# Will this change to a Trainium2 kernel pass its check?

The kernel runs 3 model parts in a row (ast, sdxl, stablelm) on the 8 cores of one Trainium2 chip. It is written with Tile and Bass and kept as a source tree under src/, which a build step joins into one file. The check builds it, runs it in the instruction-level simulator with the race detector on, and compares the outputs with a reference. The source before the change passes.

## The change

~~~diff
--- a/src/ast/attention.py
+++ b/src/ast/attention.py
@@ -17,7 +17,7 @@
     bias, banks = p.wide_of("b_o", i), k.arena.banks[4:6]
     seeds = [seed(k, bank, bias[:, at : at + n], (0, p.x[:, at : at + n])) for (_, _, at, n), bank in zip(PIECES, banks)]
     k.stream.ahead = 4
-    k.stream.window(19, (k.pe, k.pe.at))
+    k.stream.window((19, 22)[i], (k.pe, k.pe.at))
     filler()
     project(k, p, f"ast{i}_o", p.mix_in, PIECES, banks, seeds, HEADS.phases(p.got), meanwhile)
 
--- a/src/ast/layer.py
+++ b/src/ast/layer.py
@@ -46,7 +46,7 @@
         if i == 0:
             mlp(k, p, i, False, warm, clear_rest)
         else:
-            mlp(k, p, i, True, warm, lambda: memory.send(k, sdxl, far=True), between={OWN_BLOCKS - 1: lambda: [stage() for stage in stages[3:]]})
+            mlp(k, p, i, True, warm, between={OWN_BLOCKS - 1: lambda: [stage() for stage in stages[3:]]})
 def gather(k, p, y0_all):
     tally, mark = p.x_mark
     tally.wait(k.nc.gpsimd, mark)
--- a/src/common/arena.py
+++ b/src/common/arena.py
@@ -45,9 +45,10 @@
     h_flat=(39680, 7680),
     sdxl_hTq=(54528, 7680),
     scratch=(30336, 2304),
-    KTc=(33280, 2560),
-    Vs=(27776, 2560),
-    Vc=(35840, 3840),
+    KV=(33280, 5120),
+    keys=(57600, 2560),
+    KTc=(30336, 2560),
+    Vc=(43520, 3840),
     mem=(57600, 4096),
     q2=(7680, 3840),
     PTc=(39680, 3840),
--- a/src/sdxl/cross_attention.py
+++ b/src/sdxl/cross_attention.py
@@ -41,6 +41,7 @@
     bank.claim(nc.tensor)
     for j in range(4):
         pair, side = 2 * n + j // 2, j % 2
+        k.act.wait(nc.tensor, p.keys_mark)
         ins = nc.tensor.matmul(bank.ap[:OWN, j * MEM : (j + 1) * MEM], lhsT=p.q2[:, pair, side, :], rhs=p.KTc[:, pair, :], start=True, stop=True)
     k.pe.wait(nc.vector, k.pe.tick(ins))
     src = bank.ap[:OWN].rearrange("t (j m) -> t j m", j=4)
--- a/src/sdxl/layer.py
+++ b/src/sdxl/layer.py
@@ -12,6 +12,7 @@
 def rest(k, p, y0, after_share, steps, meanwhile):
     p.load_wide(k, ("b_co", "b_down"))
     memory.clear_q2(k, p)
+    memory.turn_keys(k, p)
     out(k, p, y0)
     cross(k, p)
     mlp(k, p, after_share, steps, meanwhile)
--- a/src/sdxl/memory.py
+++ b/src/sdxl/memory.py
@@ -1,16 +1,17 @@
-from src.common.dims import BF16, CORES, DIE, HEAD, P
-from src.sdxl.config import MEM, MEM_CHUNKS, OWN_KV
+from src.common.dims import BF16, HEAD, P
+from src.sdxl.config import CHUNKS, MEM, MEM_CHUNKS, OWN_KV
 def constants(k, p):
     nc = k.nc
     def pool(emit):
         k.pool.wait(nc.gpsimd, k.pool.at)
         k.pool.tick(emit())
-    pool(lambda: nc.gpsimd.memset(p.Vc[:, :, HEAD], 1.0))
     pool(lambda: nc.gpsimd.memset(p.nmcT[:], 0.0))
     pool(lambda: nc.gpsimd.tensor_copy(p.onehot[:], k.ident[:, 0:4].unsqueeze(2).to_broadcast([P, 4, P])))
 def clear_q2(k, p):
     nc = k.nc
     k.pe.wait(nc.gpsimd, k.pe.at)
+    k.pool.wait(nc.gpsimd, k.pool.at)
+    p.ones_mark = k.pool.tick(nc.gpsimd.memset(p.Vc[:, :, HEAD:], 1.0))
     for side, rows in ((0, slice(HEAD, P)), (1, slice(0, HEAD))):
         k.pool.wait(nc.gpsimd, k.pool.at)
         k.pool.tick(nc.gpsimd.memset(p.q2[rows, :, side, :], 0.0))
@@ -30,61 +31,56 @@
         bank.give(k.act)
     p.memT_mark = k.act.at
 def make(k, p, stages):
-    stages[0]()
-    keys(k, p)
-    stages[1]()
-    values(k, p)
+    bank = k.arena.banks[0]
+    k.act.wait(k.nc.tensor, p.memT_mark)
+    bank.claim(k.nc.tensor)
+    for n, key in enumerate(("ck", "cv")):
+        stages[n]()
+        m = own(k, p, f"sdxl_{key}", bank.ap[:, n * OWN_KV : (n + 1) * OWN_KV])
+    k.pe.wait(k.nc.scalar, m)
+    p.own_mark = k.act.tick(k.nc.scalar.copy(p.kv_own[:], bank.ap[:, : 2 * OWN_KV]))
+    bank.give(k.act)
     stages[2]()
-def keys(k, p):
-    nc, bank = k.nc, k.arena.banks[0]
-    w = k.stream.use("sdxl_ck")
-    k.act.wait(nc.tensor, p.memT_mark)
-    bank.claim(nc.tensor)
-    for rows, col in ((P, 0), (OWN_KV - P, P)):
-        for c in range(MEM_CHUNKS):
-            ins = nc.tensor.matmul(
-                bank.ap[:rows, col : col + MEM], lhsT=w[:, c, col : col + rows], rhs=p.memT[:, c, :], start=c == 0, stop=c == MEM_CHUNKS - 1
-            )
+def own(k, p, name, out):
+    w = k.stream.use(name)
+    for c in range(MEM_CHUNKS):
+        ins = k.nc.tensor.matmul(out, lhsT=p.memT[:, c, :], rhs=w[:, c, :], start=c == 0, stop=c == MEM_CHUNKS - 1)
     m = k.pe.tick(ins)
-    k.stream.release("sdxl_ck", m)
-    k.pe.wait(nc.scalar, m)
-    k.act.tick(nc.scalar.copy(p.k_own[:, 0, :], bank.ap[:, :MEM]))
-    k.act.tick(nc.scalar.copy(p.k_own[: OWN_KV - P, 1, :], bank.ap[: OWN_KV - P, MEM : 2 * MEM]))
-    bank.give(k.act)
-def values(k, p):
-    nc, bank = k.nc, k.arena.banks[1]
-    w = k.stream.use("sdxl_cv")
-    bank.claim(nc.tensor)
-    for c in range(MEM_CHUNKS):
-        ins = nc.tensor.matmul(bank.ap[:, :OWN_KV], lhsT=p.memT[:, c, :], rhs=w[:, c, :], start=c == 0, stop=c == MEM_CHUNKS - 1)
-    m = k.pe.tick(ins)
-    k.stream.release("sdxl_cv", m)
-    k.pe.wait(nc.scalar, m)
-    k.act.tick(nc.scalar.copy(p.v_own[:], bank.ap[:, :OWN_KV]))
-    bank.give(k.act)
-    p.v_own_mark = k.act.at
-def send(k, p, far):
-    k.act.wait(k.nc.gpsimd, p.v_own_mark)
-    k.exchange.send("memory", lambda me, to: key_moves(p, me) + value_moves(p, me), distances=range(DIE, CORES) if far else range(DIE))
-    if not far:
-        p.got["memory"] = k.exchange.got("memory")
-def cuts(start, count, *steps):
-    edges = {0, count}
-    for origin, step in steps:
-        edges |= {e for e in range(1, count) if (start + e - origin) % step == 0}
-    edges = sorted(edges)
-    return [(a, b - a) for a, b in zip(edges, edges[1:])]
-def key_moves(p, me):
-    out, first = [], OWN_KV * me
-    for s, n in cuts(first, OWN_KV, (0, P), (first, P)):
-        g = first + s
-        out.append((p.k_own[s % P : s % P + n, s // P, :], p.KTc[g % P : g % P + n, g // P, :]))
-    return out
-def value_moves(p, me):
-    return [(p.v_own[:], p.Vs[:, OWN_KV * me : OWN_KV * (me + 1)])]
+    k.stream.release(name, m)
+    return m
+def send(k, p):
+    k.act.wait(k.nc.gpsimd, p.own_mark)
+    k.exchange.send("memory", lambda me, to: [(p.kv_own[:], p.KV[:, me, :])])
+    p.got["memory"] = k.exchange.got("memory")
+def turn_keys(k, p):
+    nc, banks = k.nc, k.arena.banks[6:8]
+    tally, mark = p.got["memory"]
+    tally.wait(nc.vector, mark)
+    k.pe.wait(nc.vector, p.h_pair_read[1])
+    k.dve.wait(nc.tensor, k.dve.tick(nc.vector.tensor_copy(p.keys[:].rearrange("m (r c) -> m r c", c=OWN_KV), p.KV[:, :, :OWN_KV])))
+    half = CHUNKS // 2
+    for n, bank in enumerate(banks):
+        bank.claim(nc.tensor)
+        out = bank.ap.bitcast(BF16)
+        for j in range(half):
+            c = half * n + j
+            ins = nc.tensor.transpose(out[:, j * MEM : (j + 1) * MEM], p.keys[:, c * P : (c + 1) * P], k.ident[:])
+        k.pe.wait(nc.scalar, k.pe.tick(ins))
+        k.act.tick(nc.scalar.copy(p.KTc[:, half * n : half * (n + 1), :].rearrange("p c m -> p (c m)"), out[:, : half * MEM]))
+        bank.give(k.act)
+    p.keys_mark = k.act.at
 def spread_values(k, p):
     tally, mark = p.got["memory"]
-    for eng in (k.nc.vector, k.nc.tensor):
-        tally.wait(eng, mark)
-    p.spread = k.dve.tick(k.nc.vector.tensor_copy(p.Vc[:, :, :HEAD], p.Vs[:].rearrange("m (h e) -> m h e", e=HEAD)))
+    tally.wait(k.nc.vector, mark)
+    k.pool.wait(k.nc.vector, p.ones_mark)
+    src = p.KV[:].rearrange("m (q s) x -> m q s x", s=2)
+    dst = p.Vc[:].rearrange("m (q h) e -> m q h e", h=5)
+    part = HEAD // 2
+    for side in range(2):
+        first = OWN_KV + side * part
+        whole = src[:, :, side, first : first + 2 * HEAD].rearrange("m q (h e) -> m q h e", e=HEAD)
+        k.dve.tick(k.nc.vector.tensor_copy(dst[:, :, 3 * side : 3 * side + 2, :HEAD], whole))
+        rest = OWN_KV + (1 - side) * 2 * HEAD
+        k.dve.tick(k.nc.vector.tensor_copy(dst[:, :, 2, side * part : (side + 1) * part], src[:, :, side, rest : rest + part]))
+    p.spread = k.dve.at
 
--- a/src/sdxl/plan.py
+++ b/src/sdxl/plan.py
@@ -1,6 +1,6 @@
 from src.common.arena import KEPT, KEPT_PLAN, SHARED, SHARED_PLAN
 from src.common.consts import Columns
-from src.common.dims import BF16, DIE, F32, HEAD, OWN, P, UNIT
+from src.common.dims import BF16, CORES, DIE, F32, HEAD, OWN, P, UNIT
 from src.common.heads import HeadRows
 from src.common.stream import Entry, Grouped, Side, rows
 from src.common.tally import Slot
@@ -39,10 +39,10 @@
         self.mixT = a.shared("mixT", [P, 3 * UNIT], BF16, tag="sdxl_mixT")
         self.mem = a.shared("mem", [MEM, MEM_CHUNKS * P], BF16)
         self.memT = a.kept("memT", [P, MEM_CHUNKS, MEM], BF16)
-        self.k_own = a.kept("kvc", [P, 2, MEM], BF16, tag="k_own")
-        self.v_own = a.put("v_own", [MEM, OWN_KV], BF16, KEPT + KEPT_PLAN["kvc"][0] + 512)
+        self.kv_own = a.kept("kvc", [MEM, 2 * OWN_KV], BF16, tag="kv_own")
+        self.KV = a.shared("KV", [MEM, CORES, 2 * OWN_KV], BF16)
+        self.keys = a.shared("keys", [MEM, WIDTH], BF16)
         self.KTc = a.shared("KTc", [P, CHUNKS, MEM], BF16)
-        self.Vs = a.shared("Vs", [MEM, WIDTH], BF16)
         self.Vc = a.shared("Vc", [MEM, 2 * CHUNKS, HEAD + 2], BF16)
         self.onehot = a.kept("onehot", [P, 4, P], BF16)
         self.q2 = a.shared("q2", [P, CHUNKS, 2, OWN], BF16)
--- a/src/sdxl/self_attention.py
+++ b/src/sdxl/self_attention.py
@@ -16,7 +16,7 @@
         again=2,
     )
     share(k, p, norm, y0, lambda: k.warm(11, k.arena.banks[1]), buffer=p.hTq)
-    memory.send(k, p, far=False)
+    memory.send(k, p)
     k.warm(1, k.arena.banks[5])
     kqv(k, p, Split("sdxl", HEADS, CHUNKS, BANKS, START, LATER))
 def out(k, p, y0):
~~~

## Review

The diff moves KTc and Vc in the shared arena, adds KV and keys there, drops Vs and rewrites src/sdxl/memory.py. From the first arena hunk: where do the shared ranges lie, and which names overlap the new ranges?

~~~text
$ cat -n src/common/arena.py | sed -n '1,80p'
1	from src.common.dims import BANK, BF16, F32, P
2	from src.common.tally import Slot
3	RING = 91 * 1024
4	KEPT = RING
5	KEPT_PLAN = dict(
6	    ident=(0, 256),
7	    cols=(256, 1024),
8	    wide=(1280, 9216),
9	    x=(10496, 5120),
10	    memT=(15616, 4096),
11	    b_down=(15616, 2560),
12	    xn=(20736, 2560),
13	    hT=(23296, 1920),
14	    mix_in=(25216, 1920),
15	    stats=(27136, 192),
16	    small=(27328, 64),
17	    nm2=(27392, 64),
18	    nmb=(27456, 64),
19	    recs=(27520, 64),
20	    onehot=(27584, 1024),
21	    nmc=(28608, 64),
22	    nmcT=(28672, 1152),
23	    kvc=(29824, 832),
24	    lm_tables=(30656, 512),
25	    lm_cos=(31168, 384),
26	    lm_sin=(31840, 384),
27	    lm_masks=(32512, 512),
28	    idle=(33024, 1024),
29	    lm_shift=(34048, 32),
30	    token=(34112, 64),
31	    ones=(34176, 192),
32	)
33	KEPT_BYTES = 34368
34	SHARED = KEPT + KEPT_BYTES
35	SHARED_PLAN = dict(
36	    Q=(0, 3840),
37	    K=(3840, 7680),
38	    V=(11520, 3968),
39	    PT0=(15488, 4608),
40	    PT1=(20096, 4608),
41	    mixT=(24704, 2304),
42	    mixn0=(27008, 384),
43	    mixn1=(27392, 384),
44	    ast_hT=(49920, 4608),
45	    h_flat=(39680, 7680),
46	    sdxl_hTq=(54528, 7680),
47	    scratch=(30336, 2304),
48	    KTc=(33280, 2560),
49	    Vs=(27776, 2560),
50	    Vc=(35840, 3840),
51	    mem=(57600, 4096),
52	    q2=(7680, 3840),
53	    PTc=(39680, 3840),
54	    mix_tok=(27904, 2560),
55	    hT_all=(49920, 7680),
56	    sdxl_part=(21760, 7680),
57	    ast_hid=(39680, 4608),
58	    ast_part=(44288, 1536),
59	    ast_sums=(62208, 1536),
60	    sums_in=(39680, 10240),
61	    hid=(57600, 7680),
62	    act0=(65280, 768),
63	    act1=(66048, 768),
64	    lm_hT=(0, 3840),
65	    lm_xres=(3840, 2048),
66	    lm_K=(5888, 3072),
67	    lm_V=(8960, 2112),
68	    lm_K_far=(11520, 3072),
69	    lm_V_far=(14592, 2112),
70	    lm_Q=(16704, 3072),
71	    lm_wv=(29440, 10240),
72	    lm_cos0=(39680, 384),
73	    lm_cos1=(40064, 384),
74	    lm_sin0=(40448, 384),
75	    lm_sin1=(40832, 384),
76	    lm_PT0=(42752, 1344),
77	    lm_PT1=(44096, 1344),
78	    lm_mixT=(45440, 1536),
79	    lm_y=(46976, 2048),
80	    lm_mix_all=(49920, 6144),
~~~

The ranges up to arena.py:80 are printed: new KTc (30336 to 32896) overlaps scratch, lm_wv and 128 bytes of mix_tok (27904 to 30464); new Vc (43520 to 47360) overlaps h_flat, ast_hid, ast_part, sums_in, lm_PT0, lm_PT1, lm_mixT and lm_y; keys (57600 to 60160) overlaps sdxl_hTq, mem and hid; KV (33280 to 38400) overlaps lm_wv. From the diff's plan hunk: which tiles does the sdxl plan allocate there?

~~~text
$ cat -n src/sdxl/plan.py | sed -n '1,80p'
1	from src.common.arena import KEPT, KEPT_PLAN, SHARED, SHARED_PLAN
2	from src.common.consts import Columns
3	from src.common.dims import BF16, DIE, F32, HEAD, OWN, P, UNIT
4	from src.common.heads import HeadRows
5	from src.common.stream import Entry, Grouped, Side, rows
6	from src.common.tally import Slot
7	from src.sdxl.config import CHUNKS, HEADS, MEM, MEM_CHUNKS, OWN_BLOCKS, OWN_KV, WIDTH
8	COLUMN_KEYS = ("g_a", "b_a", "g_c", "b_c", "g_m", "b_m", "b_gate", "b_up")
9	WIDE_KEYS = ("b_o", "b_co", "b_down")
10	def halves(k, key):
11	    w = k.ins[f"sdxl_w_{key}"]
12	    return [Entry(f"sdxl_{key}{i}", CHUNKS, rows(w, 0, CHUNKS, 640 * i, 640)) for i in range(2)]
13	def memory_weights(k):
14	    return [Entry(f"sdxl_{key}", MEM_CHUNKS, Grouped(k.ins[f"sdxl_w_{key}"], MEM_CHUNKS)) for key in ("ck", "cv")]
15	def weights(k):
16	    k_q_v = [rows(k.ins[f"sdxl_w_{key}"], 0, CHUNKS) for key in "kqv"]
17	    out = [Entry("sdxl_kq", CHUNKS, *k_q_v[:2]), Entry("sdxl_v", CHUNKS, k_q_v[2])]
18	    out += [Entry(f"sdxl_o{i}", CHUNKS, HeadRows(k.ins["sdxl_w_o"], HEADS, 640 * i, 640)) for i in range(2)]
19	    for key in ("cq", "co"):
20	        out += halves(k, key)
21	    for i in range(2):
22	        for key in ("gate", "up"):
23	            out.append(Entry(f"sdxl_{key}{i}", CHUNKS, rows(k.ins[f"sdxl_w_{key}"], 0, CHUNKS, 640 * i, 640)))
24	    out += [Entry(f"sdxl_down{i}", 5, rows(k.ins["sdxl_w_down"], 5 * i, 5)) for i in range(2)]
25	    return out
26	class Plan:
27	    def __init__(self, k, ast):
28	        a = k.arena
29	        self.got = ast.got
30	        self.cols = self.columns(k)
31	        self.x = a.kept("x", [OWN, WIDTH], F32, tag="sdxl_x")
32	        self.y1 = a.kept("x", [OWN, WIDTH], BF16, tag="sdxl_y1")
33	        self.wide = a.kept("wide", [1, len(WIDE_KEYS) - 1, WIDTH], BF16, tag="sdxl_wide")
34	        self.b_down = a.kept("b_down", [1, WIDTH], BF16)
35	        self.hTq, self.h_pair_read = a.shared("sdxl_hTq", [P, DIE, CHUNKS, OWN], BF16), None
36	        self.h_flat = a.shared("h_flat", [P, CHUNKS, UNIT], BF16, tag="sdxl_h_flat")
37	        self.Q, self.K, self.V, self.PT, self.mixn, self.mix_in = ast.Q, ast.K, ast.V, ast.PT, ast.mixn, ast.mix_in
38	        self.maxima = ast.maxima
39	        self.mixT = a.shared("mixT", [P, 3 * UNIT], BF16, tag="sdxl_mixT")
40	        self.mem = a.shared("mem", [MEM, MEM_CHUNKS * P], BF16)
41	        self.memT = a.kept("memT", [P, MEM_CHUNKS, MEM], BF16)
42	        self.k_own = a.kept("kvc", [P, 2, MEM], BF16, tag="k_own")
43	        self.v_own = a.put("v_own", [MEM, OWN_KV], BF16, KEPT + KEPT_PLAN["kvc"][0] + 512)
44	        self.KTc = a.shared("KTc", [P, CHUNKS, MEM], BF16)
45	        self.Vs = a.shared("Vs", [MEM, WIDTH], BF16)
46	        self.Vc = a.shared("Vc", [MEM, 2 * CHUNKS, HEAD + 2], BF16)
47	        self.onehot = a.kept("onehot", [P, 4, P], BF16)
48	        self.q2 = a.shared("q2", [P, CHUNKS, 2, OWN], BF16)
49	        self.nmc = a.kept("nmc", [OWN, 2 * CHUNKS], BF16)
50	        self.nmcT = a.kept("nmcT", [P, 3, 2 * OWN], BF16)
51	        self.PTc = a.shared("PTc", [P, 2 * CHUNKS, OWN], BF16)
52	        self.mix_tok = a.shared("mix_tok", [OWN, 2 * CHUNKS, HEAD], BF16)
53	        self.rec = a.kept("stats", [OWN, 2 * CHUNKS], F32, tag="sdxl_rec")
54	        self.hT_all = a.shared("hT_all", [P, 4, CHUNKS, OWN], BF16)
55	        self.acts = [Slot(a.shared(f"act{i}", [P, UNIT], BF16)[:]) for i in range(2)]
56	        self.hid = a.shared("hid", [P, OWN_BLOCKS, 4 * OWN], BF16)
57	        self.part = a.shared("sdxl_part", [P, 3, WIDTH], BF16)
58	        self.sums_in = a.shared("sums_in", [OWN, 4, WIDTH], BF16)
59	    def wide_of(self, key):
60	        return self.b_down[:] if key == "b_down" else self.wide[:, WIDE_KEYS.index(key), :]
61	    def columns(self, k):
62	        parts = [(key, k.ins[f"sdxl_{key}"][:]) for key in COLUMN_KEYS]
63	        return Columns(k, "sdxl", KEPT + KEPT_PLAN["cols"][0] + 480, parts, SHARED + SHARED_PLAN["scratch"][0] + 512)
64	    def memory_items(self, k):
65	        return [
66	            Side("mem", lambda: k.side("mem", self.mem[:], k.ins["sdxl_mem"][:, :]), 4096),
67	            *memory_weights(k),
68	        ]
69	    def load_wide(self, k, keys):
70	        k.dve.wait(k.nc.sync, k.dve.at)
71	        for key in keys:
72	            k.side(f"sdxl_{key}", self.wide_of(key), k.ins[f"sdxl_{key}"][:].rearrange("(o n) -> o n", o=1))
~~~

From the names in the arena hunk and the overlapping entries: where over the whole of src are scratch, mix_tok, h_flat, sums_in, lm_wv, hTq, h_pair_read and the memory tally used?

~~~text
$ grep -rnE 'scratch|mix_tok|h_flat|sums_in|lm_wv|p\.wv\b|hTq|h_pair_read|"memory"|memory\.' src
src/sdxl/self_attention.py:18:    share(k, p, norm, y0, lambda: k.warm(11, k.arena.banks[1]), buffer=p.hTq)
src/sdxl/self_attention.py:19:    memory.send(k, p, far=False)
src/sdxl/layer.py:14:    memory.clear_q2(k, p)
src/sdxl/mlp.py:17:        lands_on=("k0", "k", "v", *HEADS.arrivals(), "memory", "past"),
src/sdxl/mlp.py:79:    moves = [(p.part[q : q + n, chunk, :], p.sums_in[row : row + n, slot, :]) for row, n, chunk, q in runs]
src/sdxl/mlp.py:97:            ins = accumulate(k, bank, cols, [(k.ident[:OWN, :OWN], p.sums_in[:, slot, part] if slot else p.part[:OWN, 0, part])])
src/sdxl/plan.py:35:        self.hTq, self.h_pair_read = a.shared("sdxl_hTq", [P, DIE, CHUNKS, OWN], BF16), None
src/sdxl/plan.py:36:        self.h_flat = a.shared("h_flat", [P, CHUNKS, UNIT], BF16, tag="sdxl_h_flat")
src/sdxl/plan.py:52:        self.mix_tok = a.shared("mix_tok", [OWN, 2 * CHUNKS, HEAD], BF16)
src/sdxl/plan.py:58:        self.sums_in = a.shared("sums_in", [OWN, 4, WIDTH], BF16)
src/sdxl/plan.py:63:        return Columns(k, "sdxl", KEPT + KEPT_PLAN["cols"][0] + 480, parts, SHARED + SHARED_PLAN["scratch"][0] + 512)
src/sdxl/memory.py:68:    k.exchange.send("memory", lambda me, to: key_moves(p, me) + value_moves(p, me), distances=range(DIE, CORES) if far else range(DIE))
src/sdxl/memory.py:70:        p.got["memory"] = k.exchange.got("memory")
src/sdxl/memory.py:86:    tally, mark = p.got["memory"]
src/sdxl/cross_attention.py:13:    memory.spread_values(k, p)
src/sdxl/cross_attention.py:96:    wide, dst = rec.unsqueeze(3).to_broadcast([OWN, n, 4, HEAD]), p.mix_tok[:, heads, :].rearrange("t (b j) e -> t b j e", b=n)
src/sdxl/cross_attention.py:108:        src = p.mix_tok[:, 2 * (first + j) : 2 * (first + j) + 2, :].rearrange("t h e -> t (h e)")
src/schedule.py:44:            memory.constants(k, s)
src/common/arena.py:45:    h_flat=(39680, 7680),
src/common/arena.py:46:    sdxl_hTq=(54528, 7680),
src/common/arena.py:47:    scratch=(30336, 2304),
src/common/arena.py:54:    mix_tok=(27904, 2560),
src/common/arena.py:60:    sums_in=(39680, 10240),
src/common/arena.py:71:    lm_wv=(29440, 10240),
src/common/mlp.py:20:        if p.h_pair_read:
src/common/mlp.py:21:            p.h_pair_read[0].wait(eng, p.h_pair_read[1])
src/common/mlp.py:108:    p.h_pair_read = (k.pe, k.pe.at)
src/common/qkv.py:62:            ins = T.matmul(bank.ap[:, :OWN], lhsT=w[:, b * P : (b + 1) * P], rhs=p.hTq[:, 0, c, :], start=n == 0, stop=n == last)
src/common/qkv.py:67:    p.flat_marks[slot] = k.dve.tick(k.nc.vector.tensor_copy(p.h_flat[:, :, slot * OWN : (slot + 1) * OWN], p.hTq[:, slot]))
src/common/qkv.py:73:        ins = k.nc.tensor.matmul(out, lhsT=w[:, c, b * P : (b + 1) * P], rhs=p.hTq[:, a:z, c, :], start=c == 0, stop=c == s.chunks - 1)
src/common/qkv.py:103:            self.p.h_pair_read = (self.k.pe, self.k.pe.at)
src/common/qkv.py:120:            h = p.h_flat[:, c, n * P : (n + 1) * P]
src/ast/layer.py:32:            qkv(k, p, i, x, warm, dict(pair_a=lambda: memory.turn(k, sdxl)))
src/ast/layer.py:43:            out(k, p, i, lambda: memory.make(k, sdxl, stages[:3]))
src/ast/layer.py:49:            mlp(k, p, i, True, warm, lambda: memory.send(k, sdxl, far=True), between={OWN_BLOCKS - 1: lambda: [stage() for stage in stages[3:]]})
src/ast/mlp.py:65:    ex.send("sum", lambda me, to: [(flat(p.part[:]), flat(p.sums_in[:]))], distances=(1,))
src/ast/mlp.py:82:            ins = nc.tensor.matmul(out, lhsT=p.sums_in[:, c, :], rhs=k.ident[:], start=False, stop=True, skip_group_check=True)
src/ast/plan.py:46:    return Columns(k, "ast", KEPT + KEPT_PLAN["cols"][0] + 96, parts, SHARED + SHARED_PLAN["scratch"][0] + 256)
src/ast/plan.py:64:        self.hTq = self.hT_all = a.shared("ast_hT", [P, DIE, CHUNKS, OWN], BF16)
src/ast/plan.py:65:        self.h_flat = a.shared("h_flat", [P, CHUNKS, UNIT], BF16, tag="ast_h_flat")
(49 lines in all)
~~~

sdxl_hTq, h_flat, mix_tok, KV and keys are all live tiles of src/sdxl/plan.py; columns stages at scratch plus 512. Hazards named: (a) keys over hTq, mem and hid; (b) KTc over mix_tok; (c) Vc over h_flat and sums_in; (d) remote landings on KV; (e) wait counts; (f) window and block order. From the cross_attention hunk: in what order are KTc and q2 accessed?

~~~text
$ cat -n src/sdxl/cross_attention.py | sed -n '1,80p'
1	from src.common.dims import ACTF, ALU, AXIS, BF16, HEAD, OWN, P, SCALE
2	from src.common.norm import layer_norm
3	from src.common.residual import project, seed
4	from src.sdxl import memory
5	from src.sdxl.config import CHUNKS, EPS, HEADS, MEM, NORM_BANKS, PIECES
6	GROUPS = ((0, 4), (4, 4), (8, 2))
7	V_COLS = HEAD + 1
8	def queries(k, p, between):
9	    nc, cols = k.nc, p.cols
10	    g, b = (lambda c: cols.get("g_c", c)), (lambda c: cols.get("b_c", c))
11	    ready = layer_norm(k, p.x, EPS, NORM_BANKS, g, b, filler=lambda: k.warm(9, k.arena.banks[5]))
12	    k.warm(1, k.arena.banks[5])
13	    memory.spread_values(k, p)
14	    for half, bank in enumerate(k.arena.banks[0:2]):
15	        w = k.stream.use(f"sdxl_cq{half}")
16	        bank.claim(nc.tensor)
17	        for n, (c, tally, mark) in enumerate(ready):
18	            tally.wait(nc.tensor, mark)
19	            if (half, n) == (1, CHUNKS // 2):
20	                between()
21	            for j in range(5):
22	                out, lhsT = bank.ap[:, j * OWN : (j + 1) * OWN], w[:, c, j * P : (j + 1) * P]
23	                ins = nc.tensor.matmul(out, lhsT=lhsT, rhs=k.norm.hT[:, c, :], start=(n, j) == (0, 0), stop=n == CHUNKS - 1, skip_group_check=True)
24	        m = k.pe.tick(ins)
25	        k.stream.release(f"sdxl_cq{half}", m)
26	        src = bank.ap[:, : 5 * OWN].rearrange("p (j n) -> p j n", j=5)
27	        for side, (eng, tally) in enumerate(((nc.vector, k.dve), (nc.scalar, k.act))):
28	            rows = slice(side * HEAD, (side + 1) * HEAD)
29	            k.pe.wait(eng, m)
30	            dst = p.q2[rows, 5 * half : 5 * half + 5, side, :]
31	            p.q2_marks[half, side] = tally, tally.tick(nc.scalar.copy(dst, src[rows]) if side else nc.vector.tensor_copy(dst, src[rows]))
32	            bank.give(tally)
33	    k.norm.hT_free = [(k.pe, k.pe.at)]
34	def scores(k, p, n):
35	    nc = k.nc
36	    bank = k.arena.banks[(0, 6)[n % 2]]
37	    for half in range(1 if n < 2 else 2):
38	        for side in range(2):
39	            tally, mark = p.q2_marks[half, side]
40	            tally.wait(nc.tensor, mark)
41	    bank.claim(nc.tensor)
42	    for j in range(4):
43	        pair, side = 2 * n + j // 2, j % 2
44	        ins = nc.tensor.matmul(bank.ap[:OWN, j * MEM : (j + 1) * MEM], lhsT=p.q2[:, pair, side, :], rhs=p.KTc[:, pair, :], start=True, stop=True)
45	    k.pe.wait(nc.vector, k.pe.tick(ins))
46	    src = bank.ap[:OWN].rearrange("t (j m) -> t j m", j=4)
47	    k.dve.tick(nc.vector.tensor_reduce(p.nmc[:, 4 * n : 4 * n + 4], src, axis=AXIS.X, op=ALU.max, negate=True))
48	    bank.give(k.dve)
49	    return k.dve.at
50	def maxima(k, p, g, mark):
51	    nc, bank = k.nc, k.arena.banks[7]
52	    first, count = GROUPS[g]
53	    k.dve.wait(nc.tensor, mark)
54	    bank.claim(nc.tensor)
55	    out = bank.ap.bitcast(BF16)[:count, : 2 * OWN]
56	    for side in range(2):
57	        src = p.nmc[:, 2 * first + side : 2 * (first + count) : 2]
58	        ins = nc.tensor.transpose(out[:, side * OWN : (side + 1) * OWN], src, k.ident[:OWN, :OWN])
59	    k.pe.wait(nc.scalar, k.pe.tick(ins))
60	    k.act.tick(nc.scalar.copy(p.nmcT[:count, g, :], out))
61	    bank.give(k.act)
62	    return k.act.at
63	def probs(k, p, g, mark):
64	    nc = k.nc
65	    first, count = GROUPS[g]
66	    k.act.wait(nc.tensor, mark)
67	    marks = []
68	    for half in range(count // 2):
69	        bank = k.arena.banks[2 + half]
70	        bank.claim(nc.tensor)
71	        for j in range(2):
72	            pair = first + 2 * half + j
73	            out = bank.ap[:, j * 2 * OWN : (j + 1) * 2 * OWN]
74	            nc.tensor.matmul(out, lhsT=p.KTc[:, pair, :], rhs=p.q2[:, pair].rearrange("p s n -> p (s n)"), start=True, stop=False)
75	            ins = nc.tensor.matmul(out, lhsT=p.onehot[:, pair - first, :], rhs=p.nmcT[:, g, :], start=False, stop=True)
76	        k.pe.wait(nc.scalar, k.pe.tick(ins))
77	        dst = p.PTc[:, 2 * first + 4 * half : 2 * first + 4 * half + 4, :].rearrange("p h n -> p (h n)")
78	        marks.append(k.act.tick(nc.scalar.activation(dst, bank.ap[:, : 4 * OWN], ACTF.Exp, scale=SCALE)))
79	        bank.give(k.act)
80	    return marks
~~~

The grep showed src/common/mlp.py:20-21 waiting on h_pair_read, and 108 setting it. From those lines: what does the block code wait on before it writes the hidden tile?

~~~text
$ cat -n src/common/mlp.py | sed -n '1,80p'
1	from src.common.dims import ACTF, ALU, OWN, P
2	from src.common.norm import layer_norm
3	from src.common.residual import seed
4	class Norm:
5	    def __init__(self, eps, gain, shift, banks, groups, lands_on=(), **layer_norm):
6	        self.eps, self.gain, self.shift, self.banks = eps, gain, shift, banks
7	        self.groups, self.lands_on, self.layer_norm = groups, lands_on, layer_norm
8	class Mlp:
9	    def __init__(self, layer, chunks, blocks, gated, bias, wide, norm, entry, done, windows):
10	        self.layer, self.chunks, self.blocks, self.gated = layer, chunks, blocks, gated
11	        self.bias, self.wide, self.groups, self.norm, self.entry, self.done, self.windows = bias, wide, norm.groups, norm, entry, done, windows
12	        self.width = chunks * P
13	def share(k, p, c, x, filler=None, buffer=None):
14	    nc, ex = k.nc, k.exchange
15	    buffer = p.hT_all if buffer is None else buffer
16	    out = buffer[:, 0]
17	    for eng in (nc.vector, nc.scalar):
18	        for _, name in c.groups[1:]:
19	            ex.sent(name).wait(eng, ex.sent(name).at)
20	        if p.h_pair_read:
21	            p.h_pair_read[0].wait(eng, p.h_pair_read[1])
22	    p.h_ready = layer_norm(k, x, c.eps, c.banks, c.gain, c.shift, out=out, filler=filler, **c.layer_norm)
23	    for tally in (k.dve, k.act):
24	        tally.wait(nc.gpsimd, tally.at)
25	    if c.lands_on:
26	        ex.drain(*c.lands_on)
27	    src = out.rearrange("p c n -> p (c n)")
28	    to_slot = lambda me, to: [(src, buffer[:, me ^ to].rearrange("p c n -> p (c n)"))]
29	    for slots, name in c.groups[1:]:
30	        for slot in slots:
31	            ex.send(name, to_slot, distances=(slot,))
32	    for _, name in c.groups[1:]:
33	        p.got[name] = ex.got(name)
34	def seeds(k, p, c, pieces, banks):
35	    k.loaded(c.wide[0], k.nc.tensor)
36	    tally, mark = p.x_mark
37	    tally.wait(k.nc.vector, mark)
38	    return [seed(k, bank, c.wide[1][:, at : at + n], (0, p.x[:, at : at + n])) for (_, _, at, n), bank in zip(pieces, banks)]
39	def weights(k, c, name, m, j):
40	    entry, chunk, block = c.entry(name, m, j)
41	    return k.stream.use(entry)[:, chunk, block * P : (block + 1) * P]
42	def hidden(k, p, c, between={}):
43	    nc, banks = k.nc, k.arena.banks
44	    unit, p.hid_marks = 0, {}
45	    names = ("gate", "up") if c.gated else ("up",)
46	    k.warm(1, banks[5])
47	    together = {}
48	    first = [(m, i) for m in range(6 // len(names)) for i in range(len(names))]
49	    for n, (j, tally, mark) in enumerate(p.h_ready):
50	        tally.wait(nc.tensor, mark)
51	        for m, i in first:
52	            bank = banks[len(names) * m + i]
53	            if n == 0:
54	                bank.claim(nc.tensor)
55	            ins = nc.tensor.matmul(
56	                bank.ap[:, :OWN], lhsT=weights(k, c, names[i], m, j), rhs=p.hT_all[:, 0, j, :], start=n == 0, stop=n == len(p.h_ready) - 1
57	            )
58	            if n == len(p.h_ready) - 1:
59	                together[m, i] = k.pe.tick(ins)
60	    for slots, got in c.groups:
61	        if got:
62	            tally, mark = p.got[got]
63	            tally.wait(nc.tensor, mark)
64	        if c.windows.get(got):
65	            k.stream.window(c.windows[got], k.exchange.left(got))
66	        n = len(slots)
67	        cols = slice(slots[0] * OWN, (slots[-1] + 1) * OWN)
68	        for m in range(c.blocks):
69	            if unit in between:
70	                between[unit]()
71	            if unit in c.windows:
72	                k.stream.window(c.windows[unit], (k.pe, k.pe.at))
73	            out = p.hid[:, m, cols]
74	            for i, name in enumerate(names):
75	                bank = banks[(len(names) * unit + i) % 6]
76	                if slots == (0,) and (m, i) in together:
77	                    mark = together[m, i]
78	                else:
79	                    bank.claim(nc.tensor)
80	                    for j in range(c.chunks):
~~~

The grep pointed to src/sdxl/mlp.py:17, where the tally memory is in a list called lands_on, and to 79, where sums_in is a remote destination. This bears on hazards (c) and (d): which exchanges must have landed before the remote writes?

~~~text
$ cat -n src/sdxl/mlp.py | sed -n '1,80p'
1	from src.common.dims import OWN, P
2	from src.common.heads import token_runs
3	from src.common.mlp import Mlp, Norm, hid_ready, hidden, seeds, share
4	from src.common.residual import accumulate, settle
5	from src.sdxl.config import CHUNKS, EPS, HEADS, NORM_BANKS, OWN_BLOCKS, PIECES
6	EARLY = (29, 28, 27, 26)
7	ORDER = (2, 1, 0)
8	SEEDS = {10: (0, 1), 11: (2,), 12: (3,)}
9	def mlp(k, p, after_share, steps, meanwhile):
10	    cols = p.cols
11	    norm = Norm(
12	        EPS,
13	        lambda c: cols.get("g_m", c),
14	        lambda c: cols.get("b_m", c),
15	        NORM_BANKS,
16	        (((0,), None), ((1,), "pair"), ((2, 3), "die")),
17	        lands_on=("k0", "k", "v", *HEADS.arrivals(), "memory", "past"),
18	    )
19	    c = Mlp(
20	        "sdxl",
21	        CHUNKS,
22	        OWN_BLOCKS,
23	        gated=True,
24	        bias=lambda name, m: cols.get(f"b_{name}", m),
25	        wide=("sdxl_b_down", p.wide_of("b_down")),
26	        norm=norm,
27	        entry=lambda name, m, j: (f"sdxl_{name}{m // 5}", j, m % 5),
28	        done=lambda name, m: [f"sdxl_{name}{m // 5}"] if m % 5 == 4 else [],
29	        windows={"die": 34, 25: 25},
30	    )
31	    tally, mark = p.got["past"]
32	    tally.wait(k.nc.gpsimd, mark)
33	    k.stream.ahead = 4
34	    share(k, p, norm, p.x, lambda: k.warm(9, k.arena.banks[5]))
35	    after_share()
36	    early, rest = map(list, steps)
37	    hidden(k, p, c, {unit: lambda n=n: take(early, n) for n, unit in enumerate(EARLY)})
38	    k.stream.ahead = 5
39	    k.stream.window(17, (k.pe, k.pe.at))
40	    marks = partial(k, p, rest, lambda n: seeds(k, p, c, PIECES[n : n + 1], k.arena.banks[n : n + 1]))
41	    collect(k, p, marks, meanwhile)
42	def take(work, left):
43	    count = -(-len(work) // (left + 1))
44	    for step in work[:count]:
45	        step()
46	    del work[:count]
47	def partial(k, p, steps, seeds):
48	    nc, banks = k.nc, k.arena.banks
49	    n, marks, p.part_marks = 0, [], {}
50	    for tb in ORDER:
51	        for _, _, at, cols in PIECES:
52	            bank = banks[n % 6]
53	            bank.claim(nc.tensor)
54	            for m in range(OWN_BLOCKS):
55	                hid_ready(k, p, m)
56	                w = k.stream.use(f"sdxl_down{m // 5}")
57	                lhsT = p.hid[:, m, tb * P : (tb + 1) * P]
58	                ins = nc.tensor.matmul(bank.ap[:, :cols], lhsT=lhsT, rhs=w[:, m % 5, at : at + cols], start=m == 0, stop=m == OWN_BLOCKS - 1)
59	            eng, tally = ((nc.vector, k.dve), (nc.scalar, k.act))[n % 2]
60	            k.pe.wait(eng, k.pe.tick(ins))
61	            dst, src = p.part[:, tb, at : at + cols], bank.ap[:, :cols]
62	            tally.tick(nc.vector.tensor_copy(dst, src) if tally is k.dve else nc.scalar.copy(dst, src))
63	            bank.give(tally)
64	            p.part_marks[tb, at] = tally, tally.at
65	            n += 1
66	            for piece in SEEDS.get(n, ()):
67	                marks += seeds(piece)
68	            take(steps, max(0, 9 - n))
69	        for slot in (3, 2, 1):
70	            if OWN * slot // P == tb:
71	                for tally in (k.dve, k.act):
72	                    tally.wait(nc.gpsimd, tally.at)
73	                send_slot(k, p, slot)
74	    for i in range(2):
75	        k.stream.release(f"sdxl_down{i}")
76	    return marks
77	def send_slot(k, p, slot):
78	    runs = token_runs(0, at=OWN * slot)
79	    moves = [(p.part[q : q + n, chunk, :], p.sums_in[row : row + n, slot, :]) for row, n, chunk, q in runs]
80	    k.exchange.send("sums", lambda me, to: moves, distances=(slot,), ends=lambda d: f"sums{d}")
~~~

share waits h_pair_read for vector and scalar, then gpsimd drains tallies, memory among them; mlp.py:12-33 shows no wait on keys. The sums sends (hazard c) go out inside partial (69-73), after hidden's waits on pair and die. From the calls in the diff, where is the exchange code?

~~~text
$ grep -rnE 'def (send|got|sent|drain|left|mark|window|use|release|ahead|claim|give|wait|tick|mlp|project|out|rest|kqv|stages|lm_.*)\(|distances|\.drain\(|range\(CORES|"lm_wv|"past"|SLOTS|\.sent\(|stream\.window|banks\[(6|7)|BANKS =|START =|LATER =|PAIR_|start_kqv' src
src/sdxl/self_attention.py:22:def out(k, p, y0):
src/sdxl/self_attention.py:34:    k.stream.window(52, p.almost)
src/sdxl/self_attention.py:35:    ex.sent("y0").wait(nc.scalar, ex.sent("y0").at)
src/sdxl/config.py:8:NORM_BANKS = ((0, 3, False), (3, 5, True), (5, 8, False), (8, 10, True))
src/sdxl/config.py:9:Y0_BANKS = ((0, 2, False), (2, 3, True), (3, 4, False), (4, 6, True))
src/sdxl/config.py:12:BANKS = ((0, 1, 2, 3, 6), (4, 5, 4), (0, 1, 2))
src/sdxl/config.py:13:START, LATER = ("v", "v", "own", "q", "far", "v", "row", "v"), (("q",),)
src/sdxl/layer.py:12:def rest(k, p, y0, after_share, steps, meanwhile):
src/sdxl/mlp.py:9:def mlp(k, p, after_share, steps, meanwhile):
src/sdxl/mlp.py:17:        lands_on=("k0", "k", "v", *HEADS.arrivals(), "memory", "past"),
src/sdxl/mlp.py:31:    tally, mark = p.got["past"]
src/sdxl/mlp.py:39:    k.stream.window(17, (k.pe, k.pe.at))
src/sdxl/mlp.py:80:    k.exchange.send("sums", lambda me, to: moves, distances=(slot,), ends=lambda d: f"sums{d}")
src/sdxl/memory.py:21:        bank = banks[6 + h]
src/sdxl/memory.py:66:def send(k, p, far):
src/sdxl/memory.py:68:    k.exchange.send("memory", lambda me, to: key_moves(p, me) + value_moves(p, me), distances=range(DIE, CORES) if far else range(DIE))
src/sdxl/cross_attention.py:51:    nc, bank = k.nc, k.arena.banks[7]
src/sdxl/cross_attention.py:102:    nc, bank = k.nc, k.arena.banks[6]
src/sdxl/cross_attention.py:121:        k.exchange.sent(name).wait(nc.vector, k.exchange.sent(name).at)
src/sdxl/cross_attention.py:123:    k.stream.window(52)
src/schedule.py:32:        k.stream.window(9)
src/schedule.py:39:        a.got["past"] = k.exchange.past()
src/schedule.py:49:        stages = [lambda: s.cols.turn(k.arena.banks[6]), *lm_plan.constants(k, q, *k.arena.banks[6:8])]
src/schedule.py:62:        k.exchange.drain()
src/common/section.py:19:def hand_over(k, tensor, name, ranks=range(CORES), eng=None):
src/common/stream.py:35:    def use(self, name, eng=None):
src/common/stream.py:49:    def release(self, name, mark=None):
src/common/stream.py:51:    def window(self, kilobytes, *after):
src/common/mlp.py:19:            ex.sent(name).wait(eng, ex.sent(name).at)
src/common/mlp.py:26:        ex.drain(*c.lands_on)
src/common/mlp.py:31:            ex.send(name, to_slot, distances=(slot,))
src/common/mlp.py:65:            k.stream.window(c.windows[got], k.exchange.left(got))
src/common/mlp.py:72:                k.stream.window(c.windows[unit], (k.pe, k.pe.at))
src/common/tally.py:6:    def tick(self, ins, by=1):
src/common/tally.py:13:    def wait(self, eng, mark):
src/common/tally.py:21:    def claim(self, eng):
src/common/tally.py:25:    def give(self, tally, mark=None):
src/common/exchange.py:15:    def sent(self, name):
src/common/exchange.py:19:    def left(self, name):
src/common/exchange.py:20:        return self.sent(name), self.sent(name).at
(92 lines in all)
~~~

From the layer hunk of the diff, hazards (a), (e) and (f) need the whole order around the sdxl steps, and the first grep pointed to src/ast/layer.py:32-49. In which order do turn, make, stages, mlp and send run?

~~~text
$ cat -n src/ast/layer.py | sed -n '1,60p'
1	from src.ast.attention import out, qkv
2	from src.ast.config import HEADS, LAYERS, OWN_BLOCKS, WIDTH
3	from src.ast.mlp import mlp
4	from src.common.attend import attend
5	from src.common.consts import clear_qk, ones_row
6	from src.common.dims import HEAD, OWN
7	from src.common.norm import measure
8	from src.sdxl import memory
9	def run(k, p, warm, constants, more_loads, stages, sdxl):
10	    nc = k.nc
11	    clear_qk(k, p.Q, p.K, p.V, slice(0, HEADS.units))
12	    cleared = k.dve.at
13	    loaded = k.loaded("x", nc.vector)
14	    for a in (0, 384):
15	        measure(k, p.x_in[:, a : a + 384], *loaded)
16	    k.warm(8, k.arena.banks[5])
17	    def in_norm():
18	        warm(5)
19	        p.early.turn(k.arena.banks[0])
20	    def first_steps():
21	        p.ones = ones_row(k, p.K, slice(0, HEADS.units), cleared)
22	        p.x_mark = k.dve, k.dve.tick(nc.vector.tensor_copy(p.x[:, :WIDTH], p.x_in[:]))
23	    def clear_rest():
24	        rest = slice(HEADS.units, 5)
25	        clear_qk(k, p.Q, p.K, p.V, rest)
26	        ones_row(k, p.K, rest, k.dve.at)
27	    for i in range(LAYERS):
28	        x = p.x_in if i == 0 else p.x
29	        if i == 0:
30	            qkv(k, p, i, x, in_norm, dict(pair_a=first_steps, die_a=lambda: p.cols.turn(k.arena.banks[7])))
31	        else:
32	            qkv(k, p, i, x, warm, dict(pair_a=lambda: memory.turn(k, sdxl)))
33	            tally, mark = k.exchange.left("die_b")
34	            tally.wait(nc.sync, mark)
35	            more_loads()
36	        v_bias = lambda u, i=i: p.cols.by_layer("b_v", i, u)[:HEAD]
37	        attend(k, p, HEADS, windows=(0, 22, 0), v_bias=v_bias)
38	        if i == 0:
39	            constants()
40	        if i == 0:
41	            out(k, p, i, lambda: k.warm(4, k.arena.banks[3]), lambda: k.warm(2, k.arena.banks[3]))
42	        else:
43	            out(k, p, i, lambda: memory.make(k, sdxl, stages[:3]))
44	        if i == 1:
45	            sdxl.load_wide(k, ("b_o",))
46	        if i == 0:
47	            mlp(k, p, i, False, warm, clear_rest)
48	        else:
49	            mlp(k, p, i, True, warm, lambda: memory.send(k, sdxl, far=True), between={OWN_BLOCKS - 1: lambda: [stage() for stage in stages[3:]]})
50	def gather(k, p, y0_all):
51	    tally, mark = p.x_mark
52	    tally.wait(k.nc.gpsimd, mark)
53	    k.exchange.send("y0", lambda me, to: [(p.y0[:, :], y0_all[me * OWN : (me + 1) * OWN, :])] if to == 0 else [])
54	    k.exchange.got("y0")
~~~

The earlier grep placed the reads of hTq at src/common/qkv.py:62-73, the h_flat reads at 120 and the h_pair_read mark at 103; all bear on hazards (a) and (c). Which reads of hTq slots come before the mark?

~~~text
$ cat -n src/common/qkv.py | sed -n '52,131p'
52	    k.exchange.send(name, plan, distances=(DIE,))
53	    p.got[name] = k.exchange.got(name)
54	def own(k, p, s, banks):
55	    T, last = k.nc.tensor, len(p.h_ready) - 1
56	    for n, (c, tally, mark) in enumerate(p.h_ready):
57	        tally.wait(T, mark)
58	        w = k.stream.use_chunk(f"{s.layer}_kq", c)
59	        for b, bank in enumerate(banks):
60	            if n == 0:
61	                bank.claim(T)
62	            ins = T.matmul(bank.ap[:, :OWN], lhsT=w[:, b * P : (b + 1) * P], rhs=p.hTq[:, 0, c, :], start=n == 0, stop=n == last)
63	    k.pe.tick(ins)
64	def spread(k, p, slot, ready):
65	    for tally, mark in ready:
66	        tally.wait(k.nc.vector, mark)
67	    p.flat_marks[slot] = k.dve.tick(k.nc.vector.tensor_copy(p.h_flat[:, :, slot * OWN : (slot + 1) * OWN], p.hTq[:, slot]))
68	def block(k, p, s, b, slots, bank):
69	    w = k.stream.use(f"{s.layer}_kq")
70	    a, z = slots[0], slots[-1] + 1
71	    out = bank.ap[:, a * OWN : z * OWN].rearrange("p (s t) -> p s t", t=OWN)
72	    for c in range(s.chunks):
73	        ins = k.nc.tensor.matmul(out, lhsT=w[:, c, b * P : (b + 1) * P], rhs=p.hTq[:, a:z, c, :], start=c == 0, stop=c == s.chunks - 1)
74	    return k.pe.tick(ins)
75	def evacuate(k, p, s, b, bank, mark, engines=None):
76	    nc = k.nc
77	    for side, (eng, tally) in enumerate(engines or ((nc.vector, k.dve), (nc.scalar, k.act))):
78	        name, u = s.contents[2 * b + side]
79	        rows = slice(side * HEAD, (side + 1) * HEAD)
80	        k.pe.wait(eng, mark)
81	        dst = p.K[0:HEAD, 0, u, :] if name == "k" else p.Q[0:HEAD, u * UNIT : (u + 1) * UNIT]
82	        src, bias = bank.ap[rows, :UNIT], s.bias(b)[rows] if s.bias else None
83	        if eng is nc.vector:
84	            tally.tick(nc.vector.tensor_copy(dst, src) if bias is None else nc.vector.tensor_scalar(dst, src, bias, None, ALU.add))
85	        else:
86	            tally.tick(nc.scalar.copy(dst, src) if bias is None else nc.scalar.activation(dst, src, ACTF.Identity, bias=bias))
87	        if name == "q":
88	            p.q_marks[u] = tally, tally.at
89	        bank.give(tally)
90	class Rest:
91	    def __init__(self, k, p, s, banks):
92	        self.k, self.p, self.s = k, p, s
93	        self.blocks = list(zip(range(s.k_blocks, s.heads.units), banks[s.k_blocks :]))
94	        self.halves = [(n, half) for n in range(V_CHUNKS) for half in range(2)]
95	        self.v_left = k.exchange.left("v")
96	        self.on_sent = None
97	    def step(self, name):
98	        if name == "q":
99	            self.queries()
100	        else:
101	            self.values()
102	        if not (self.blocks or self.halves):
103	            self.p.h_pair_read = (self.k.pe, self.k.pe.at)
104	    def queries(self):
105	        k, s = self.k, self.s
106	        b, bank = self.blocks.pop(0)
107	        mark = block(k, self.p, s, b, range(1, DIE), bank)
108	        evacuate(k, self.p, s, b, bank, mark, 2 * ((k.nc.scalar, k.act) if s.q_on_act else (k.nc.vector, k.dve),))
109	        if not self.blocks:
110	            k.stream.release(f"{s.layer}_kq", mark)
111	    def values(self):
112	        k, p, s, nc = self.k, self.p, self.s, self.k.nc
113	        n, half = self.halves.pop(0)
114	        units, bank, w = s.heads.units, k.arena.banks[s.v_banks[n]], k.stream.use(f"{s.layer}_v")
115	        out, middle = bank.ap[:, : units * HEAD], s.chunks // 2
116	        if half == 0:
117	            k.dve.wait(nc.tensor, p.flat_marks[min(n + 1, DIE - 1)])
118	            bank.claim(nc.tensor)
119	        for c in range(middle * half, s.chunks if half else middle):
120	            h = p.h_flat[:, c, n * P : (n + 1) * P]
121	            ins = nc.tensor.matmul(out, lhsT=h, rhs=w[:, c, :], start=c == 0, stop=c == s.chunks - 1)
122	        if half == 0:
123	            return
124	        k.pe.wait(nc.scalar, k.pe.tick(ins))
125	        self.v_left[0].wait(nc.scalar, self.v_left[1])
126	        k.act.tick(nc.scalar.copy(p.V[:, 0, n, 0:units, 0:HEAD], out.rearrange("p (u e) -> p u e", u=units)))
127	        bank.give(k.act)
128	        k.act.wait(nc.gpsimd, k.act.at)
129	        k.exchange.send("v", far_plan(slice(0, units), V=p.V, chunk=n), distances=(DIE,))
130	        if not self.halves:
131	            k.stream.release(f"{s.layer}_v")
~~~

qkv.py:102-103 sets h_pair_read after the listed queries and values, whose matmuls read hTq and h_flat; spread copies hTq on vector. ast/layer.py:49 had passed after_share where the diff drops it. The grep pointed to src/common/exchange.py:15-20. What are the default distances, and how do got and drain count the single memory send?

~~~text
$ cat -n src/common/exchange.py | sed -n '1,80p'
1	from concourse import bass
2	from src.common.chip import ARMS, ENGINES, FAR, NEAR, place_of, rank_of
3	from src.common.dims import CORES, DIE
4	from src.common.tally import Tally
5	PORTS = 32
6	class Exchange:
7	    def __init__(self, k):
8	        self.k, self.nc = k, k.nc
9	        self.arrivals, self.departures = {}, {}
10	        self.due = {}
11	    def arrived(self, name):
12	        if name not in self.arrivals:
13	            self.arrivals[name] = Tally(self.k.tc, f"arrived_{name}")
14	        return self.arrivals[name]
15	    def sent(self, name):
16	        if name not in self.departures:
17	            self.departures[name] = Tally(self.k.tc, f"sent_{name}")
18	        return self.departures[name]
19	    def left(self, name):
20	        return self.sent(name), self.sent(name).at
21	    def send(self, name, plan, distances=range(CORES), ends=None):
22	        ends = ends or (lambda d: name)
23	        near, far = [d for d in distances if d < DIE], [d for d in distances if d >= DIE]
24	        if far:
25	            groups = ((NEAR, near), (FAR, far))
26	        elif len(near) > 1:
27	            groups = ((NEAR, near[0::2]), (FAR, near[1::2]))
28	        else:
29	            groups = ((NEAR, near), (FAR, near))
30	        for d in distances:
31	            self.arrived(ends(d))
32	            self.due[ends(d)] = self.due.get(ends(d), 0) + ENGINES * sum(d in group for _, group in groups)
33	        counts, idle = set(), []
34	        for arm in self.nc.gpsimd.switch_core_id(n=ARMS):
35	            me = rank_of(arm)
36	            transfers = []
37	            for mask, group in groups:
38	                pieces = []
39	                for d in group:
40	                    moves = plan(me, me ^ d)
41	                    end = dict(write_sem=self.arrived(ends(d)).sem, **place_of(arm, me ^ d))
42	                    moves = [m for src, dst in moves for m in cut(src, dst)]
43	                    if near == [d]:
44	                        moves = split(moves)[groups.index((mask, group))]
45	                    elif mask == FAR:
46	                        moves = moves[len(moves) // 2 :] + moves[: len(moves) // 2]
47	                    pieces += [([src], [bass.Dst(dst, **end)]) for src, dst in moves]
48	                if pieces:
49	                    transfers.append(bass.RemoteDMATransfer(dma_engine_mask=mask, pieces=pieces))
50	            if transfers:
51	                self.nc.gpsimd.remote_dma_fused(transfers, local_sem=self.sent(name).sem)
52	                counts.add(ENGINES * len(transfers))
53	            else:
54	                idle.append(rank_of(arm))
55	        assert len(counts) == 1, (name, counts)
56	        if idle:
57	            for arm in self.nc.gpsimd.switch_core_id(n=ARMS):
58	                if rank_of(arm) in idle:
59	                    self.nc.gpsimd.sem_inc(self.sent(name).sem, max(counts))
60	        self.sent(name).expect(counts.pop())
61	    def got(self, name):
62	        return self.arrived(name), self.arrived(name).expect(self.due.pop(name))
63	    def past(self):
64	        k, n = self.k, self.sent("past").at // ENGINES
65	        k.dve.wait(self.nc.gpsimd, k.idle_mark)
66	        self.send("past", lambda me, to: [(k.idle[:32, 0:1], k.token[:, n : n + 1])], distances=(DIE,))
67	        return self.got("past")
68	    def drain(self, *names):
69	        for name, tally in self.departures.items():
70	            if not names or name in names:
71	                tally.wait(self.nc.gpsimd, tally.at)
72	def split(moves):
73	    pairs = len(moves) // 2 * 2
74	    out = [moves[0:pairs:2], moves[1:pairs:2]]
75	    for src, dst in moves[pairs:]:
76	        half = src.shape[0] // 2
77	        out[0].append((src[:half], dst[:half]))
78	        out[1].append((src[half:], dst[half:]))
79	    return out
80	def cut(src, dst):
~~~

send defaults to all eight distances (exchange.py:21), got pops the whole due (62), drain waits only departures (68-71), so one memory send and one got agree. From the arena and layer hunks: which other plan entries start between 27000 and 39999 or are placed by SHARED, and who defines after_share?

~~~text
$ grep -rnE '=\((2[7-9]|3[0-9])[0-9]{3}, |SHARED \+|SHARED_PLAN\[|after_share|def mlp|[^_.a-z]rest\(|attend\(k|\.later|kqv\(|"wv"|lm_wv|wv\[' src
src/sdxl/self_attention.py:21:    kqv(k, p, Split("sdxl", HEADS, CHUNKS, BANKS, START, LATER))
src/sdxl/layer.py:11:    attend(k, p, HEADS, windows=(13, 26, 13), after_v=gather, gelu=False)
src/sdxl/layer.py:12:def rest(k, p, y0, after_share, steps, meanwhile):
src/sdxl/layer.py:17:    mlp(k, p, after_share, steps, meanwhile)
src/sdxl/mlp.py:9:def mlp(k, p, after_share, steps, meanwhile):
src/sdxl/mlp.py:35:    after_share()
src/sdxl/plan.py:63:        return Columns(k, "sdxl", KEPT + KEPT_PLAN["cols"][0] + 480, parts, SHARED + SHARED_PLAN["scratch"][0] + 512)
src/schedule.py:59:        lm.attend(k, q)
src/common/arena.py:15:    stats=(27136, 192),
src/common/arena.py:16:    small=(27328, 64),
src/common/arena.py:17:    nm2=(27392, 64),
src/common/arena.py:18:    nmb=(27456, 64),
src/common/arena.py:19:    recs=(27520, 64),
src/common/arena.py:20:    onehot=(27584, 1024),
src/common/arena.py:21:    nmc=(28608, 64),
src/common/arena.py:22:    nmcT=(28672, 1152),
src/common/arena.py:23:    kvc=(29824, 832),
src/common/arena.py:24:    lm_tables=(30656, 512),
src/common/arena.py:25:    lm_cos=(31168, 384),
src/common/arena.py:26:    lm_sin=(31840, 384),
src/common/arena.py:27:    lm_masks=(32512, 512),
src/common/arena.py:28:    idle=(33024, 1024),
src/common/arena.py:29:    lm_shift=(34048, 32),
src/common/arena.py:30:    token=(34112, 64),
src/common/arena.py:31:    ones=(34176, 192),
src/common/arena.py:42:    mixn0=(27008, 384),
src/common/arena.py:43:    mixn1=(27392, 384),
src/common/arena.py:45:    h_flat=(39680, 7680),
src/common/arena.py:47:    scratch=(30336, 2304),
src/common/arena.py:48:    KTc=(33280, 2560),
src/common/arena.py:49:    Vs=(27776, 2560),
src/common/arena.py:50:    Vc=(35840, 3840),
src/common/arena.py:53:    PTc=(39680, 3840),
src/common/arena.py:54:    mix_tok=(27904, 2560),
src/common/arena.py:57:    ast_hid=(39680, 4608),
src/common/arena.py:60:    sums_in=(39680, 10240),
src/common/arena.py:71:    lm_wv=(29440, 10240),
src/common/arena.py:72:    lm_cos0=(39680, 384),
src/common/arena.py:86:TOTAL = SHARED + SHARED_BYTES
src/common/arena.py:105:        off, size = SHARED_PLAN[name]
(58 lines in all)
~~~

The send count is closed by exchange.py:32 and 62. From the window and make hunks, the diff widens stream.window to 22 for i = 1 and keeps stages[1] between ck and cv. The grep pointed to src/common/stream.py:35-51: what do use, release and window require, and can the wider window block the queue?

~~~text
$ cat -n src/common/stream.py | sed -n '20,95p'
20	    def __init__(self, name, emit, size):
21	        self.name, self.emit, self.bytes = name, emit, size
22	class Stream:
23	    def __init__(self, k):
24	        self.k, self.nc, self.eng = k, k.nc, k.nc.sync
25	        self.sems = [Tally(k.tc, f"load{i}") for i in range(2 * AHEAD)]
26	        self.queue, self.resident, self.by_name, self.late = [], [], {}, []
27	        self.head = 0
28	        self.steps = []
29	        self.ahead = 3
30	    def add(self, items):
31	        self.queue += items
32	        for e in items:
33	            assert e.name not in self.by_name, e.name
34	            self.by_name[e.name] = e
35	    def use(self, name, eng=None):
36	        e = self.by_name[name]
37	        while e.ap is None or e.ahead:
38	            self.late.append(self.queue[0].name)
39	            assert self._open(), f"{name}: the ring is too small for this order"
40	            self._next()
41	        for tally, mark in e.marks:
42	            tally.wait(eng or self.nc.tensor, mark)
43	        return e.ap
44	    def use_chunk(self, name, c):
45	        e = self.by_name[name]
46	        end, tally, mark = next(s for s in e.steps if s[0] > c)
47	        tally.wait(self.nc.tensor, mark)
48	        return e.ap[:, c, :]
49	    def release(self, name, mark=None):
50	        self.by_name[name].freed = self.k.pe.at if mark is None else mark
51	    def window(self, kilobytes, *after):
52	        left = 1024 * kilobytes
53	        while self.queue and self._open():
54	            e = self.queue[0]
55	            size = e.bytes if isinstance(e, Side) else e.bytes // e.chunks * (e.ahead[0].stop - e.ahead[0].start)
56	            if size > left:
57	                return
58	            for tally, mark in after:
59	                tally.wait(self.eng, mark)
60	            self._next()
61	            left -= size
62	    def _open(self):
63	        e = self.queue[0]
64	        if isinstance(e, Side) or e.ap is not None:
65	            return True
66	        at = self.head if self.head + e.bytes <= RING else 0
67	        over = [r for r in self.resident if r.offset < at + e.bytes and r.offset + r.bytes > at]
68	        if any(r.freed is None for r in over):
69	            return False
70	        e.over = [r.freed for r in over]
71	        self.resident = [r for r in self.resident if r not in over] + [e]
72	        e.offset = at
73	        flat = self.k.arena.ring[:, at // 2 : at // 2 + e.bytes // 2]
74	        e.ap = flat.rearrange("p (c m) -> p c m", c=e.chunks)
75	        step = min([max(1, STEP // (2 * e.cols)), *(src.group for _, _, src in e.sources if isinstance(src, Grouped))])
76	        e.ahead = [slice(c, min(c + step, e.chunks)) for c in range(0, e.chunks, step)]
77	        self.head = at + e.bytes
78	        return True
79	    def _next(self):
80	        e = self.queue[0]
81	        if isinstance(e, Side):
82	            self.queue.pop(0)
83	            e.emit()
84	            return
85	        for freed in e.over:
86	            self.k.pe.wait(self.eng, freed)
87	        part = e.ahead.pop(0)
88	        self._step([(e.ap[p, c, at : at + n], ap) for at, n, src in e.sources for p, c, ap in parts(src, part)])
89	        e.steps.append((part.stop, *self.steps[-1]))
90	        e.marks = [s[1:] for s in e.steps[-AHEAD:]]
91	        if not e.ahead:
92	            self.queue.pop(0)
93	    def _step(self, moves):
94	        if len(self.steps) >= self.ahead:
95	            tally, mark = self.steps[-self.ahead]
~~~

stream.py:51-62 returns from window when the ring is not open and adds waits on given marks, so windows do not stall by themselves; the limited grep printed ast_hid at 39680, above the new KTc and KV, but did not show the signature in src/ast/mlp.py.

## Verdict

1. The change sends keys and values to all cores once, into KV, and builds KTc and Vc locally. 2. Counts: exchange.py:21 defaults to all distances; lines 32 and 62 use the same due. One send, one got: closed. 3. KV (33280 to 38400) overlaps, in the arena lines printed, Vc and KTc of the old plan (both moved) and lm_wv. The code that writes lm_wv was not read: open, likely ordered after cross-attention. 4. keys (57600 to 60160) overlaps slots 1 and 2 of sdxl_hTq. spread reads them on vector (qkv.py:67), and PE waits for those copies (qkv.py:117) before h_pair_read; PE reads end at h_pair_read (qkv.py:102-103), on which the copy waits. 5. Vc (43520 to 47360) overlaps h_flat; clear_q2 waits for k.pe.at. sums_in lands on Vc, but share makes gpsimd wait for k.dve.at and k.act.at (mlp.py:23-24) before it sends, and a peer's sums follow its wait for those shares (mlp.py:60-63). 6. mix_tok ends at 30464, 128 bytes into KTc: head 19 of the last group. Its write follows the last scores and probs if it waits for PE; cross_attention.py:96 was seen in part: likely closed. 7. hid overlaps keys; its matmuls follow the transposes on PE. 8. KTc over scratch, the after_share default in src/ast/mlp.py and banks 6 and 7 after attend stay open, likely harmless. 9. The value slices cover 5 heads per core pair, heads 0, 1, split 2, 3, 4, correctly. The heaviest risk, reuse of hTq, is ordered.

Forecast: passes.

## The check

~~~text
tile_stack_ast_sdxl_stablelm.py: 37 modules, 2745 lines
Relative error of output 0 in the simulator: 3.935e-03
Relative error of output 1 in the simulator: 4.765e-03
Relative error of output 2 in the simulator: 5.059e-03
1 passed
~~~

## What the pass rests on

The changed kernel passed, with relative errors of 3.935e-03, 4.765e-03 and 5.059e-03, so the open items did not matter to the result, though their lines stay unread. In turn_keys the wait on the memory arrivals stands before the first read of KV. Does the kernel fail when just that wait is taken away?

In turn_keys the vector engine waits for the memory tally before it copies the key columns of KV to keys. That wait orders the remote writes of all eight cores into KV, counted by exchange.py:32 and 62, before this first read. The later wait in spread_values comes after the read and cannot guard it. Other arrivals, such as those of heads or v, have their own semaphores and likely say nothing of KV. Without the wait, the copy should be unordered with the remote writes, and the race detector should report it even if the data has arrived.

~~~diff
--- a/src/sdxl/memory.py
+++ b/src/sdxl/memory.py
@@ -55,7 +55,6 @@
 def turn_keys(k, p):
     nc, banks = k.nc, k.arena.banks[6:8]
     tally, mark = p.got["memory"]
-    tally.wait(nc.vector, mark)
     k.pe.wait(nc.vector, p.h_pair_read[1])
     k.dve.wait(nc.tensor, k.dve.tick(nc.vector.tensor_copy(p.keys[:].rearrange("m (r c) -> m r c", c=OWN_KV), p.KV[:, :, :OWN_KV])))
     half = CHUNKS // 2
~~~

Data race: the race detector should raise RaceCondition on KV between a remote write of the memory exchange and the vector copy into keys in turn_keys. The build itself should still go through.

~~~text
tile_stack_ast_sdxl_stablelm.py: 37 modules, 2744 lines
E   concourse.bass_interp.WorkerRaceCondition: Worker process crashed during simulation: 1 (exit code 1), 2 (exit code 1), 3 (exit code 1), 4 (exit code 1), 5 (exit code 1), 6 (exit code 1), 7 (exit code 1), 8 (exit code 1)
E   Worker 1 raised bass_rust.RaceCondition: Multi-core race on timed_kernel/KV_140: prior op issued by core 5, current op issued by core 0 (detected on core 0)
E   READ(timed_kernel/KV_140) without proper synchronization with prior op WRITE(timed_kernel/KV_140) that updates arrived_memory to 8, but this READ only waited on arrived_memory >= 0.
E   Prior Instruction I-11304 :  PL RemoteDMAHostgenTriggerAnt out=[dt.bfloat16@timed_kernel/KV_140_set+1600:[[2560, 32], [1, 320]], dt.bfloat16@timed_kernel/KV_140_set+83520:[[2560, 32], [1, 320]], dt.bfloat16@timed_kernel/KV_140_set+165440:[[2560, 32], [1, 320]], dt.bfloat16@timed_kernel/KV_140_set+247360:[[2560, 32], [1, 320]], dt.bfloat16@timed_kernel/KV_140_set+1600:[[2560, 32], [1, 320]], dt.bfloat16@timed_kernel/KV_140_set+83520:[[2560, 32], [1, 320]], dt.bfloat16@timed_kernel/KV_140_set+165440:[[2560, 32], [1, 320]], dt.bfloat16@timed_kernel/KV_140_set+247360:[[2560, 32], [1, 320]], dt.bfloat16@timed_kernel/KV_140_set+1600:[[2560, 32], [1, 320]], dt.bfloat16@timed_kernel/KV_140_set+83520:[[2560, 32], [1, 320]], dt.bfloat16@timed_kernel/KV_140_set+165440:[[2560, 32], [1, 320]], dt.bfloat16@timed_kernel/KV_140_set+247360:[[2560, 32], [1, 320]], dt.bfloat16@timed_kernel/KV_140_set+1600:[[2560, 32], [1, 320]], dt.bfloat16@timed_kernel/KV_140_set+83520:[[2560, 32], [1, 320]], dt.bfloat16@timed_kernel/KV_140_set+165440:[[2560, 32], [1, 320]], dt.bfloat16@timed_kernel/KV_140_set+247
E   Current Instruction I-15413 : DVE TensorCopy out=[dt.bfloat16@timed_kernel/keys_141_set:[[1280, 128], [1, 1280]]] in=[dt.bfloat16@timed_kernel/KV_140_set:[[2560, 128], [320, 8], [1, 160]]]  update:S[dve_done]++1 layer=timed_kernel
E   Prior WRITE AP: PhysicalAccessPattern(ap=[[2560, 32], [1, 320]], offset=83520, dtype=dt.bfloat16, dynamic_ap_info=None, memref='timed_kernel/KV_140', memsetref='timed_kernel/KV_140_set', shape_register=None, bass_ap=None)
E   Current READ AP: PhysicalAccessPattern(ap=[[2560, 128], [320, 8], [1, 160]], offset=0, dtype=dt.bfloat16, dynamic_ap_info=None, memref='timed_kernel/KV_140', memsetref='timed_kernel/KV_140_set', shape_register=None, bass_ap=None)
E   Shadow view of prior WRITE:1160
E   Shadow view of current READ:1479
E   Prior Instruction Traceback:
E     File "test_sim_stack_ast_sdxl_stablelm.py", line 1161, in test_tile_stack_ast_sdxl_stablelm
E       _rtest()
E     File "test_sim_stack_ast_sdxl_stablelm.py", line 867, in test_tile_stack_ast_sdxl_stablelm
E       _ret = tile_stack_ast_sdxl_stablelm_kernel(tc, ins, outs)
E     File "src/main.py:36, in tile_stack_ast_sdxl_stablelm_kernel
E       schedule__run(tc, ins, outs)
E     File "src/schedule.py:51, in schedule__run
E       sdxl_layer__attention(k, s, a.y0, a.x_mark, a.ones, lambda: ast_layer__gather(k, a, y0_all))
E     File "src/sdxl/layer.py:10, in sdxl_layer__attention
E       sdxl_self_attention__qkv(k, p, y0)
E     File "src/sdxl/self_attention.py:19, in sdxl_self_attention__qkv
E       sdxl_memory__send(k, p)
E     File "src/sdxl/memory.py:53, in sdxl_memory__send
E       k.exchange.send("memory", lambda me, to: [(p.kv_own[:], p.KV[:, me, :])])
E     File "src/common/exchange.py:51, in send
E       self.nc.gpsimd.remote_dma_fused(transfers, local_sem=self.sent(name).sem)
E     File "concourse/bass.py", line 778, in checked
E   Current Instruction Traceback:
E     File "test_sim_stack_ast_sdxl_stablelm.py", line 1161, in test_tile_stack_ast_sdxl_stablelm
E       _rtest()
E     File "test_sim_stack_ast_sdxl_stablelm.py", line 867, in test_tile_stack_ast_sdxl_stablelm
E       _ret = tile_stack_ast_sdxl_stablelm_kernel(tc, ins, outs)
E     File "src/main.py:36, in tile_stack_ast_sdxl_stablelm_kernel
E       schedule__run(tc, ins, outs)
E     File "src/schedule.py:52, in schedule__run
E       sdxl_layer__rest(k, s, a.y0, lambda: stablelm_layer__clear(k, q), stablelm_layer__in_mlp(k, q), lambda: stablelm_layer__early_biases(k, q))
E     File "src/sdxl/layer.py:15, in sdxl_layer__rest
E       sdxl_memory__turn_keys(k, p)
E     File "src/sdxl/memory.py:59, in sdxl_memory__turn_keys
E       k.dve.wait(nc.tensor, k.dve.tick(nc.vector.tensor_copy(p.keys[:].rearrange("m (r c) -> m r c", c=sdxl_config__OWN_KV), p.KV[:, :, :sdxl_config__OWN_KV])))
E   caused by RuntimeError: in instruction I-15413: OpDebugInfo(OpDebugInfoData { op_name: None, tensorizer_id: None, filename: Some("tile_stack_ast_sdxl_stablelm.py"), lineno: Some(1710), bass_funcname: Some("sdxl_memory__turn_keys"), kernel_name: Some("test_tile_stack_ast_sdxl_stablelm:timed_kernel"), 
E   (The other workers' errors are in this exception's `raised`, and on stderr.)
1 failed
~~~

## Why

In src/sdxl/memory.py, send writes kv_own into KV on all eight cores, and turn_keys makes the vector engine wait for the memory tally before it copies the key columns of KV to keys. With that wait the changed kernel passed. With that line alone removed, the race detector raised RaceCondition: core 0 read KV having waited only for arrived_memory >= 0, after a write by core 5 that updates it to 8. The runs isolate this wait alone, not what orders keys over sdxl_hTq, Vc over h_flat, or KTc over mix_tok and scratch. The kernel held where the memory arrivals were waited for before their landed data was read, as in spread_values before the change, and failed where the first read of KV lacked that wait.

Read before the verdict: src/common/arena.py:1-80, src/sdxl/plan.py:1-80, src/sdxl/cross_attention.py:1-80, src/common/mlp.py:1-80, src/sdxl/mlp.py:1-80, src/ast/layer.py:1-60, src/common/qkv.py:52-131, src/common/exchange.py:1-80, src/common/stream.py:20-95.
